# Will this change to a Trainium2 kernel pass its check?

The kernel runs 3 model parts in a row (wan, longf, mobilellm) on the 8 cores of one Trainium2 chip. It is written with Tile and Bass and kept as a source tree under src/, which a build step joins into one file. The check builds it, runs it in the instruction-level simulator with the race detector on, and compares the outputs with a reference. The source before the change passes.

## The change

~~~diff
--- a/src/wan/attention.py
+++ b/src/wan/attention.py
@@ -3,7 +3,7 @@
 from src.common.exchange import broadcast
 from src.common.lines import section
 from src.wan import config as C, memkv, mod
-HEAT = ((6, 4), (7, 4), (6, 3))
+HEAT = ((7, 0), (7, 2), (7, 3))
 REFILL = (1, "w_co0")
 def unit(kit, s, n):
     sb, (h, i) = kit.sb, divmod(n, C.TILES)
@@ -27,8 +27,11 @@
     with broadcast(kit, [mod.rows(kit, "mod_b"), *heads], kinds, patterns, late=[memkv.shared(kit)]):
         with section(kit, "wan attention") as s:
             s.claim(s.pool, sb["mod_b_row"], *(sb[f"mix{h}"] for h in range(C.HEADS)))
-            second = mod.Second(kit, s)
-            pipe = Attend(kit, s, [unit(kit, s, n) for n in range(C.HEADS * C.TILES)], "wide", lambda n: 6 + n % 2, HEAT, REFILL, step=second.step)
+            second, rest = mod.Second(kit, s), memkv.Rest(kit, s)
+            def step(n, place):
+                rest.step(n, place)
+                second.step(n, place)
+            pipe = Attend(kit, s, [unit(kit, s, n) for n in range(C.HEADS * C.TILES)], "wide", lambda n: 6 + n % 2, HEAT, REFILL, step=step)
             second.freed = pipe.freed
             pipe.run()
             s.finish(s.dve, sb["vecs"])
--- a/src/wan/memkv.py
+++ b/src/wan/memkv.py
@@ -34,17 +34,27 @@
     s.dve.after(s.act, n)
     s.dve.did(nc.vector.tensor_tensor(out=sb["mk"][:], in0=psum, in1=sb["g_ck"][:], op=ALU.mult))
     s.finish(s.dve, sb["mk"], sb["g_ck"], kit.ps[3])
-def values(kit, s, psum):
-    project(kit, s, "cv", psum)
-    s.act.after(s.pe)
-    return s.act.did(kit.nc.scalar.activation(kit.sb["memkv"][:, 3:6, :], psum.rearrange("p (a b) -> p a b", a=3), ACT.Copy))
-def turn(kit, s, psum, diag):
-    nc, sb = kit.nc, kit.sb
-    for h in range(3):
-        last = nc.tensor.matmul(psum[:, h * 128:(h + 1) * 128], lhsT=sb["mk"][:, h * 128:(h + 1) * 128], rhs=diag, start=True, stop=True)
-    s.pe.did(last)
-    s.act.after(s.pe)
-    return s.act.did(nc.scalar.activation(sb["memkv"][:, 0:3, :], psum.rearrange("p (a b) -> p a b", a=3), ACT.Copy))
+class Rest:
+    def __init__(self, kit, s):
+        self.kit, self.s = kit, s
+    def step(self, n, place):
+        kit, sb, (pe, act) = self.kit, self.kit.sb, (self.s.pe, self.s.act)
+        keys, values = kit.bank(5)[:, 0:C.G], kit.bank(4)[:, 0:C.G]
+        if (n, place) == (0, "last"):
+            for h in range(3):
+                last = kit.nc.tensor.matmul(keys[:, h * 128:(h + 1) * 128], lhsT=sb["mk"][:, h * 128:(h + 1) * 128], rhs=sb["diag_m"][:], start=True, stop=True)
+            self.turned = pe.did(last)
+            project(kit, self.s, "cv", values)
+            self.projected = pe.n
+            self.s.finish(pe, sb["mk"], sb["diag_m"], sb["x_half0"], sb["brow_g"], sb["ones_sq"])
+        if (n, place) == (1, "middle"):
+            for ready, psum, at in ((self.turned, keys, 0), (self.projected, values, 3)):
+                act.after(pe, ready)
+                act.did(kit.nc.scalar.activation(sb["memkv"][:, at:at + 3, :], psum.rearrange("p (a b) -> p a b", a=3), ACT.Copy))
+            self.emptied = act.n
+            self.s.finish(act, sb["memkv"])
+        if (n, place) == (2, "middle"):
+            pe.after(act, self.emptied)
 def shared(kit):
     flat = lambda x, dims: x[:].rearrange(f"{dims} a f -> {dims} (a f)")
     return flat(kit.sb["memkv_all"], "p r"), flat(kit.sb["memkv"], "p"), "repeat", "R p f -> S p R f"
--- a/src/wan/mod.py
+++ b/src/wan/mod.py
@@ -76,14 +76,14 @@
         self.cols, self.rows = kit.bank(6)[:, 0:24], kit.bank(7)[0:12, 0:256]
     def step(self, n, place):
         kit, sb, s = self.kit, self.kit.sb, self.s
-        if (n, place) == (0, "last"):
+        if (n, place) == (1, "middle"):
             self.summed = partial(kit, s, ["w_mod_b0", "w_mod_b1", "w_mod_b2"], lambda k, b: (k, 0, b), range(24), self.cols)
-        if (n, place) == (1, "middle"):
+        if (n, place) == (1, "last"):
             self.freed[6] = empty_cols(kit, s.dve, sb["mod_b"][:], self.cols, (s.pe, self.summed))
-        if (n, place) == (1, "last"):
+        if (n, place) == (2, "middle"):
             s.pe.after(s.dve, self.freed[6])
             self.turned = turn_cols(kit, s, sb["mod_b"][:], self.rows)
-        if (n, place) == (2, "middle"):
+        if (n, place) == (3, "middle"):
             self.freed[7] = empty_rows(kit, s.dve, sb["mod_b_row"][:], self.rows, (s.pe, self.turned))
             s.finish(s.dve, sb["mod_b"], sb["mod_b_row"])
             s.finish(s.pe, sb["cond"], sb["ident_f"])
--- a/src/wan/plan.py
+++ b/src/wan/plan.py
@@ -9,19 +9,19 @@
     ("gate_cols", [128, 24], BF, "w_o", "w_co"),
     ("mod", [128, 72], F32, "w_mod", "w_co"),
     ("mem", [128, D], BF, "w_mod", "w_qkv"), 
-    ("mk", [128, G], BF, "w_qkv", "w_qkv"), ("memkv", [128, 6, 128], BF, "w_qkv", "w_o"),
+    ("mk", [128, G], BF, "w_qkv", "w_attn"), ("memkv", [128, 6, 128], BF, "w_qkv", "w_o"),
     ("memkv_all", [128, 8, 6, 128], BF, "w_qkv", "w_cross"),
-    ("brow", [128, D], BF, "w_attn", "w_cq"), ("brow_g", [128, 768], BF, "w_mod", "w_qkv"),
+    ("brow", [128, D], BF, "w_attn", "w_cq"), ("brow_g", [128, 768], BF, "w_mod", "w_attn"),
     ("g_q", [128, G], BF, "w_mod", "w_qkv"), ("g_k", [128, G], BF, "w_mod", "w_qkv"), ("g_ck", [128, G], BF, "w_mod", "w_qkv"),
     ("g_cq", [128, D], BF, "w_attn", "w_cq"),
-    *((f"x_half{j}", [128, 2, D], BF, "w_mod", "w_q" if j else "w_qkv") for j in range(2)), *((f"ln_stat{i}", [128, 21], F32, "w_mod", "w_q") for i in range(TILES)), *((f"h_t{b}", [128, KT, 256], BF, "w_q", "w_qkv") for b in range(2)),
+    *((f"x_half{j}", [128, 2, D], BF, "w_mod", "w_q" if j else "w_attn") for j in range(2)), *((f"ln_stat{i}", [128, 21], F32, "w_mod", "w_q") for i in range(TILES)), *((f"h_t{b}", [128, KT, 256], BF, "w_q", "w_qkv") for b in range(2)),
     ("cos", [128, TILES, 64], BF, "w_mod", "w_q"), ("sin", [128, TILES, 64], BF, "w_mod", "w_q"),
     ("cos2", [128, TILES, 64, 2], BF, "w_q", "w_qkv"), ("sin2", [128, TILES, 64, 2], BF, "w_q", "w_qkv"),
     ("raw", [128, 2, G], BF, "w_q", "w_qkv"), ("rope_a", [128, 2, G], BF, "w_q", "w_qkv"), ("rope_b", [128, 2, G], BF, "w_q", "w_qkv"),
     ("rot", [128, 2, TILES, G], BF, "w_q", "w_qkv"), ("square", [128, 512], BF, "w_q", "w_cq"),
     ("ssq", [128, 9], F32, "w_q", "w_qkv"), ("sum_k_row", [4, 128], F32, "w_q", "w_qkv"), ("sum_k_rows", [32, 128], F32, "w_q", "w_qkv"), ("sum_row", [5, 128], F32, "w_qkv", "w_qkv"), ("sum_rows", [40, 128], F32, "w_qkv", "w_qkv"),
     ("rstd", [128, 9], F32, "w_qkv", "w_qkv"), ("stat", [128, 64], F32, "w_o", "w_co"),
-    ("diag_k", [128, 4, 128], BF, "w_qkv", "w_qkv"), ("diag_q", [128, 4, 128], BF, "w_qkv", "w_qkv"), ("diag4", [128, 4, 128], BF, "w_o", "w_cross"), ("diag_m", [128, 128], BF, "w_qkv", "w_qkv"),
+    ("diag_k", [128, 4, 128], BF, "w_qkv", "w_qkv"), ("diag_q", [128, 4, 128], BF, "w_qkv", "w_qkv"), ("diag4", [128, 4, 128], BF, "w_o", "w_cross"), ("diag_m", [128, 128], BF, "w_qkv", "w_attn"),
     *((f"k_{o}{h}", [128, 512], BF, "w_qkv", "w_attn") for h in range(HEADS) for o in ("own", "oth")),
     ("v_own", [128, TILES, G], BF, "w_qkv", "w_attn"), ("v_oth", [128, TILES, G], BF, "w_qkv", "w_attn"),
     *((f"q_t{h}", [128, 512], BF, "w_qkv", "w_attn") for h in range(HEADS)),
--- a/src/wan/qkv.py
+++ b/src/wan/qkv.py
@@ -183,14 +183,9 @@
             dve.did(nc.vector.tensor_scalar(out=rstd[:, 4:8], in0=rstd[:, 4:8], scalar1=C.SCALE, scalar2=None, op0=ALU.mult))
             dve.after(dve)
             ready = [diagonal(kit, s, sb["diag_q"][:, i, :], rstd[:, 4 + i:5 + i]) for i in range(C.TILES)]
-            last = diagonal(kit, s, sb["diag_m"][:], rstd[:, 8:9])
-            memkv.values(kit, s, kit.bank(6)[:, 0:C.G])
-            s.touch(act, 6)
+            diagonal(kit, s, sb["diag_m"][:], rstd[:, 8:9])
             feature_major(kit, s, QUERIES, "q_t", (3, 4, 5), sb["diag_q"], ready, (None, (act, free[2]), (act, free[3])))
-            pe.after(dve, last)
-            memkv.turn(kit, s, kit.bank(7)[:, 0:C.G], sb["diag_m"][:])
-            s.touch(act, 7)
-            s.finish(act, sb["memkv"], sb["eps6"], rstd)
+            s.finish(act, sb["eps6"], rstd)
             s.finish(dve, sb["diag_q"], sb["diag_m"], rstd)
-            s.finish(pe, sb["h_t0"], sb["h_t1"], sb["ones_sq"], sb["brow_g"], sb["x_half0"], sb["rot"], sb["sum_rows"], sb["pick"], sb["ident"], sb["mk"], sb["diag_k"], sb["diag_q"], sb["diag_m"], *kit.ps)
+            s.finish(pe, sb["h_t0"], sb["h_t1"], sb["rot"], sb["sum_rows"], sb["pick"], sb["ident"], sb["diag_k"], sb["diag_q"], *kit.ps)
 
~~~

## Review

The change moves the w_cv projection and the mk turn from the qkv section into the attention pipeline. Which accesses, banks and waits does src/wan/attention.py set around the section that the change edits?

~~~text
$ cat -n src/wan/attention.py | sed -n '1,60p'
1	from src.common.attend import Attend, Part, Unit
2	from src.common.base import ALU
3	from src.common.exchange import broadcast
4	from src.common.lines import section
5	from src.wan import config as C, memkv, mod
6	HEAT = ((6, 4), (7, 4), (6, 3))
7	REFILL = (1, "w_co0")
8	def unit(kit, s, n):
9	    sb, (h, i) = kit.sb, divmod(n, C.TILES)
10	    o = kit.bank(6 + n % 2)[:, 0:128]
11	    head = slice(h * 128, (h + 1) * 128)
12	    def store(dve):
13	        count = dve.did(dve.engine.tensor_scalar(
14	            out=sb[f"mix{h}"][:, 2 * i:2 * i + 2, :], in0=o.rearrange("p (r j) -> p r j", r=2), scalar1=sb["vecs"][:, 90 + h:91 + h], scalar2=None, op0=ALU.add))
15	        if i == C.TILES - 1:
16	            s.finish(dve, sb[f"mix{h}"])
17	        return count
18	    part = Part(
19	        q=sb[f"q_t{h}"][:, i * 128:(i + 1) * 128], keys=[sb[f"k_own{h}"][:], sb[f"k_oth{h}"][:]],
20	        values=[sb[v][:, b, head] for v in ("v_own", "v_oth") for b in range(4)], out=o,
21	    )
22	    return Unit([part], store)
23	def run(kit):
24	    sb = kit.sb
25	    heads = [(sb[f"mix_all{h}"][:], sb[f"mix{h}"][:]) for h in range(C.HEADS)]
26	    kinds, patterns = ["repeat"] + ["rearrange"] * C.HEADS, ["R p f -> S (R p) f"] + ["R p S j -> S p R j"] * C.HEADS
27	    with broadcast(kit, [mod.rows(kit, "mod_b"), *heads], kinds, patterns, late=[memkv.shared(kit)]):
28	        with section(kit, "wan attention") as s:
29	            s.claim(s.pool, sb["mod_b_row"], *(sb[f"mix{h}"] for h in range(C.HEADS)))
30	            second = mod.Second(kit, s)
31	            pipe = Attend(kit, s, [unit(kit, s, n) for n in range(C.HEADS * C.TILES)], "wide", lambda n: 6 + n % 2, HEAT, REFILL, step=second.step)
32	            second.freed = pipe.freed
33	            pipe.run()
34	            s.finish(s.dve, sb["vecs"])
35	            pipe.finish(*(sb[f"{name}{h}"] for name in ("q_t", "k_own", "k_oth") for h in range(C.HEADS)), sb["v_own"], sb["v_oth"])
~~~

The section runs C.HEADS * C.TILES units whose outputs alternate between banks 6 and 7, and the broadcast takes the memkv tensors as a late member. In which order does Attend use the score banks?

~~~text
$ cat -n src/common/attend.py | sed -n '1,80p'
1	from src.common.base import ACT, ALU, AX
2	from src.common.warm import warm
3	class Part:
4	    def __init__(self, q, keys, values, out, masks=()):
5	        self.q, self.keys, self.values, self.out, self.masks = q, keys, values, out, masks
6	        self.width = 128 * len(values)
7	class Unit:
8	    def __init__(self, parts, store, ready=None):
9	        self.parts, self.store, self.ready, at = parts, store, ready, 0
10	        for part in parts:
11	            part.at, part.cut = at, slice(at, at + part.width)
12	            at += part.width
13	        self.width = at
14	def columns_of(k):
15	    return k.shape[1] if len(k.shape) == 2 else k.shape[1] * k.shape[2]
16	class Attend:
17	    def __init__(self, kit, s, units, tag, out_bank, heat=(), refill=(None, None), banks=(0, 1, 2), step=None):
18	        wide = tag == "wide"
19	        self.banks, self.step = banks, step or (lambda n, place: None)
20	        self.back = 2 if wide else len(banks)
21	        self.refill = refill
22	        self.kit, self.s, self.units, self.wide, self.out_bank, self.heat = kit, s, units, wide, out_bank, heat
23	        self.probs, self.turns = kit.sb[f"prob_{tag}"], kit.sb[f"prob_t_{tag}"]
24	        self.scored, self.topped, self.exped, self.ready, self.turned, self.emptied, self.mixed = ({} for _ in range(7))
25	        self.freed = {}
26	    def score_banks(self, n):
27	        return (2 * (n % 2), 2 * (n % 2) + 1) if self.wide else (self.banks[n % self.back],)
28	    def scores_at(self, n):
29	        return self.kit.pair(n % 2) if self.wide else self.kit.bank(self.banks[n % self.back])
30	    def turned_at(self, n):
31	        return self.kit.pair(2) if self.wide else self.kit.bank(3 + n % 2)
32	    def scores(self, n):
33	        pe, u = self.s.pe, self.units[n]
34	        if u.ready:
35	            pe.after(*u.ready())
36	        if n >= self.back:
37	            pe.after(self.s.act, self.exped[n - self.back])
38	        for part in u.parts:
39	            if part.at:
40	                pe.after(pe, pe.did(last))
41	            p, at = self.scores_at(n)[:, part.cut], 0
42	            for k in part.keys:
43	                width = columns_of(k)
44	                masks = [(b, m) for b, m in part.masks if at <= 128 * b < at + width]
45	                last = pe.engine.matmul(p[:, at:at + width], lhsT=part.q, rhs=k, start=True, stop=not masks)
46	                for j, (b, m) in enumerate(masks):
47	                    last = pe.engine.matmul(p[:, 128 * b:128 * b + 128], lhsT=self.kit.sb["ident"][:], rhs=self.kit.sb[m][:], start=False, stop=j == len(masks) - 1)
48	                at += width
49	        self.scored[n] = pe.did(last)
50	    def columns(self, n, what, j=0, count=1):
51	        at = 6 * (n % 4) + 2 * what + j
52	        return self.kit.sb["att_stat"][:, at:at + count]
53	    def top(self, n):
54	        dve, u = self.s.dve, self.units[n]
55	        dve.after(self.s.pe, self.scored[n])
56	        if n >= 4:
57	            dve.after(self.s.act, self.exped[n - 4])
58	        p, parts = self.scores_at(n), u.parts
59	        if len(parts) == 2 and parts[0].width == parts[1].width:
60	            last = dve.engine.tensor_reduce(out=self.columns(n, 0, 0, 2), in_=p[:, 0:u.width].rearrange("p (a b) -> p a b", a=2), axis=AX.X, op=ALU.max, negate=True)
61	        else:
62	            for j, part in enumerate(parts):
63	                last = dve.engine.tensor_reduce(out=self.columns(n, 0, j), in_=p[:, part.cut], axis=AX.X, op=ALU.max, negate=True)
64	        self.topped[n] = dve.did(last)
65	        self.s.touch(dve, *self.score_banks(n))
66	    def exp(self, n):
67	        act, u = self.s.act, self.units[n]
68	        act.after(self.s.dve, self.topped[n])
69	        if n >= 3:
70	            act.after(self.s.pe, self.turned[n - 3])
71	        if n >= 4:
72	            act.after(self.s.dve, self.ready[n - 4])
73	        for j, part in enumerate(u.parts):
74	            last = act.engine.activation(self.prob(n)[:, part.cut], self.scores_at(n)[:, part.cut], ACT.Exp, bias=self.columns(n, 0, j), accum_out=self.columns(n, 1, j))
75	        self.exped[n] = act.did(last)
76	        self.s.touch(act, *self.score_banks(n))
77	    def prob(self, n):
78	        return self.probs[:, n % 3, 0:self.units[n].width]
79	    def diagonal(self, n):
80	        dve = self.s.dve
~~~

The lines before showed that src/wan/attention.py passes a step function and HEAT to Attend. What remains of Attend after its first eighty lines, in particular run and freed?

~~~text
$ cat -n src/common/attend.py | sed -n '81,160p'
81	        dve.after(self.s.act, self.exped[n])
82	        if n >= 3:
83	            dve.after(self.s.pe, self.turned[n - 3])
84	        count = len(self.units[n].parts)
85	        dve.did(dve.engine.reciprocal(out=self.columns(n, 2, 0, count), in_=self.columns(n, 1, 0, count)))
86	        dve.after(dve)
87	        for j in range(count):
88	            last = dve.engine.tensor_scalar(out=self.diag(n, j), in0=self.kit.sb["ident"][:], scalar1=self.columns(n, 2, j), scalar2=None, op0=ALU.mult)
89	        self.ready[n] = dve.did(last)
90	    def diag(self, n, j):
91	        return self.kit.sb["diag"][:, n % 3, j, :]
92	    def turn(self, n):
93	        pe, act, dve, u = self.s.pe, self.s.act, self.s.dve, self.units[n]
94	        pe.after(dve, self.ready[n])
95	        back = 1 if self.wide else 2
96	        if n >= back:
97	            for line, count in self.emptied[n - back]:
98	                pe.after(line, count)
99	        t, prob, ends = self.turned_at(n), self.prob(n), {}
100	        for j, part in enumerate(u.parts):
101	            for b in range(part.at, part.at + part.width, 128):
102	                last = pe.engine.matmul(t[:, b:b + 128], lhsT=prob[:, b:b + 128], rhs=self.diag(n, j), start=True, stop=True)
103	                if b == 384:
104	                    ends[512] = pe.did(last)
105	        ends[u.width] = self.turned[n] = ends.get(u.width) or pe.did(last)
106	        out = self.turns[:, n % 3, 0:u.width]
107	        shared = self.wide and (n % 3 == 1 or n == len(self.units) - 1)
108	        split = [(act, 0, 512), (dve, 512, 1024)] if shared else [(act, 0, u.width)]
109	        self.emptied[n] = []
110	        for line, lo, hi in split:
111	            if n >= 3:
112	                line.after(pe, self.mixed[n - 3])
113	            line.after(pe, ends[hi])
114	            copy = line.engine.activation(out[:, lo:hi], t[:, lo:hi], ACT.Copy) if line is act else line.engine.tensor_copy(out[:, lo:hi], t[:, lo:hi])
115	            self.emptied[n].append((line, line.did(copy)))
116	            self.s.touch(line, *((4 + lo // 512, 4 + (hi - 1) // 512) if self.wide else (3 + n % 2,)))
117	    def mix(self, n):
118	        pe, u = self.s.pe, self.units[n]
119	        bank = self.out_bank(n)
120	        if bank in self.freed:
121	            pe.after(self.s.dve, self.freed[bank])
122	        for line, count in self.emptied[n]:
123	            pe.after(line, count)
124	        for part in u.parts:
125	            for b, v in enumerate(part.values):
126	                at = part.at + 128 * b
127	                last = pe.engine.matmul(part.out, lhsT=v, rhs=self.turns[:, n % 3, at:at + 128], start=b == 0, stop=b == len(part.values) - 1)
128	        self.mixed[n] = pe.did(last)
129	    def store(self, n):
130	        dve, u, bank = self.s.dve, self.units[n], self.out_bank(n)
131	        if u.store:
132	            dve.after(self.s.pe, self.mixed[n])
133	            self.freed[bank] = u.store(dve)
134	            self.s.touch(dve, bank)
135	    def run(self):
136	        last = len(self.units) - 1
137	        for n in range(last + 5):
138	            for m in ([n] if self.back == 2 else [0, 1] if n == 0 else [n + 1]):
139	                if m <= last:
140	                    self.scores(m)
141	            if n == self.refill[0]:
142	                self.s.refill(self.s.pe, self.scored[n], self.refill[1])
143	            if n < len(self.heat):
144	                warm(self.kit, self.s, *self.heat[n])
145	            if 0 <= n - 1 <= last:
146	                self.exp(n - 1)
147	            if 0 <= n - 2 <= last:
148	                self.diagonal(n - 2)
149	            if 0 <= n - 4 <= last:
150	                self.store(n - 4)
151	            if n <= last:
152	                self.top(n)
153	            self.step(n, "middle")
154	            if 0 <= n - 2 <= last:
155	                self.turn(n - 2)
156	            if 0 <= n - 3 <= last:
157	                self.mix(n - 3)
158	            self.step(n, "last")
159	    def finish(self, *read):
160	        kit, s = self.kit, self.s
~~~

The step hook runs in each round after top and again after mix; the heat matmuls run before exp. The change replaces values and turn of src/wan/memkv.py by a class. What do project, the key part and shared do with banks, semaphores and tiles in that file before the change?

~~~text
$ cat -n src/wan/memkv.py | sed -n '1,60p'
1	from src.common.base import ACT, ALU
2	from src.wan import config as C
3	from src.wan.bias import bias_row
4	def feature_major(kit):
5	    return kit.sb["x_half0"][:, 0, :].rearrange("p (k f) -> p k f", f=128)
6	def project(kit, s, name, psum):
7	    mem_t = feature_major(kit)
8	    bias_row(kit, psum, f"b_{name}")
9	    for i in range(2):
10	        w = s.weights(f"w_{name}{i}")
11	        for k in range(6):
12	            last = kit.nc.tensor.matmul(psum, lhsT=mem_t[:, 6 * i + k, :], rhs=w[:, k, :], start=False, stop=i == 1 and k == 5)
13	        s.pe.did(last)
14	        s.drop(f"w_{name}{i}", hold=True)
15	def turn_memory(kit, s):
16	    nc, sb = kit.nc, kit.sb
17	    for q, bank in enumerate((4, 5, 0)):
18	        for j in range(4):
19	            k = 4 * q + j
20	            last = nc.tensor.transpose(kit.bank16(bank)[:, j * 128:(j + 1) * 128], sb["mem"][:, k * 128:(k + 1) * 128], sb["ident"][:])
21	        s.act.after(s.pe, s.pe.did(last))
22	        n = s.act.did(nc.scalar.activation(feature_major(kit)[:, 4 * q:4 * q + 4, :], kit.bank16(bank)[:, 0:512].rearrange("p (a b) -> p a b", a=4), ACT.Copy))
23	        s.touch(s.act, bank)
24	    s.finish(s.pe, sb["mem"], sb["ident"])
25	    s.finish(s.act, sb["x_half0"])
26	    return n
27	def keys(kit, s, psum):
28	    nc, sb = kit.nc, kit.sb
29	    project(kit, s, "ck", psum)
30	    s.act.after(s.pe)
31	    s.act.after(s.act)
32	    n = s.act.did(nc.scalar.activation(sb["square"][:, 0:C.G], psum, ACT.Square, accum_out=sb["ssq"][:, 8:9]))
33	    s.finish(s.act, sb["square"], sb["ssq"], kit.ps[3])
34	    s.dve.after(s.act, n)
35	    s.dve.did(nc.vector.tensor_tensor(out=sb["mk"][:], in0=psum, in1=sb["g_ck"][:], op=ALU.mult))
36	    s.finish(s.dve, sb["mk"], sb["g_ck"], kit.ps[3])
37	def values(kit, s, psum):
38	    project(kit, s, "cv", psum)
39	    s.act.after(s.pe)
40	    return s.act.did(kit.nc.scalar.activation(kit.sb["memkv"][:, 3:6, :], psum.rearrange("p (a b) -> p a b", a=3), ACT.Copy))
41	def turn(kit, s, psum, diag):
42	    nc, sb = kit.nc, kit.sb
43	    for h in range(3):
44	        last = nc.tensor.matmul(psum[:, h * 128:(h + 1) * 128], lhsT=sb["mk"][:, h * 128:(h + 1) * 128], rhs=diag, start=True, stop=True)
45	    s.pe.did(last)
46	    s.act.after(s.pe)
47	    return s.act.did(nc.scalar.activation(sb["memkv"][:, 0:3, :], psum.rearrange("p (a b) -> p a b", a=3), ACT.Copy))
48	def shared(kit):
49	    flat = lambda x, dims: x[:].rearrange(f"{dims} a f -> {dims} (a f)")
50	    return flat(kit.sb["memkv_all"], "p r"), flat(kit.sb["memkv"], "p"), "repeat", "R p f -> S p R f"
~~~

The change moves the steps of Second in src/wan/mod.py to later places. Which engines, banks and waits do partial, empty_cols, turn_cols and empty_rows use?

~~~text
$ cat -n src/wan/mod.py | sed -n '1,80p'
1	from src.common.base import ACT, ALU
2	from src.common.exchange import gather
3	from src.common.lines import section
4	from src.wan import config as C
5	def load_cond(kit, s, engine):
6	    s.load("load_l", kit.sb["cond_row"], [(kit.sb["cond_row"][:], kit.ins["wan_cond"][:, :])], engine)
7	def load_vectors(kit, s, engine):
8	    sb, ins = kit.sb, kit.ins
9	    rows, blocks = sb["vec_rows"], lambda x: x.rearrange("(a b) -> a b", b=128)
10	    s.load("load_a", rows, [
11	        (rows[0:72, :], blocks(ins["wan_b_mod"][:])), (rows[72:89, :], blocks(ins["wan_b_up"][0:2176])),
12	        (rows[89:90, :], blocks(ins["wan_b_up"][2112:2240])), (rows[90:93, :], blocks(ins["wan_b_v"][:])),
13	    ], engine)
14	def partial(kit, s, names, where, blocks, psum):
15	    views = {}
16	    for b in blocks:
17	        for k in range(3):
18	            i, j, at = where(k, b)
19	            views[i] = views.get(i) or s.weights(names[i])
20	            w = views[i][:, j, at * 128:at * 128 + 128]
21	            last = kit.nc.tensor.matmul(psum[:, b:b + 1], lhsT=w, rhs=kit.sb["cond"][:, k:k + 1], start=k == 0, stop=k == 2)
22	    n = s.pe.did(last)
23	    for name in names:
24	        s.drop(name, hold=True)
25	    return n
26	def empty_cols(kit, line, cols, psum, n):
27	    line.after(*n)
28	    return line.did(line.engine.tensor_copy(cols, psum) if line.engine is kit.nc.vector else line.engine.activation(cols, psum, ACT.Copy))
29	def turn_cols(kit, s, cols, psum):
30	    for i in range(cols.shape[1] // 12):
31	        last = kit.nc.tensor.transpose(psum[:, 128 * i:128 * i + 128], cols[:, 12 * i:12 * i + 12], kit.sb["ident_f"][:])
32	    return s.pe.did(last)
33	def empty_rows(kit, line, rows, psum, n):
34	    return empty_cols(kit, line, rows, psum.rearrange("p (a f) -> p a f", a=rows.shape[1]), n)
35	def add_up(kit, s, rows, psum):
36	    return s.pe.did(kit.nc.tensor.matmul(psum, lhsT=rows, rhs=kit.sb["halves"][:], start=True, stop=True))
37	def condition(kit, s):
38	    nc, sb, (pe, act), cond = kit.nc, kit.sb, (s.pe, s.act), kit.bank(7)[:, 0:3]
39	    for k in range(3):
40	        last = nc.tensor.matmul(cond[:, k:k + 1], lhsT=sb["cond_row"][0:1, k * 128:k * 128 + 128], rhs=sb["ones_sq"][0:1, 0:1], start=True, stop=True)
41	    act.after(pe, pe.did(last))
42	    act.did(nc.scalar.activation(sb["cond"][:], cond, ACT.Silu))
43	    s.finish(act, kit.ps[3])
44	    s.finish(pe, sb["cond_row"], sb["ones_sq"])
45	def vectors(kit, s):
46	    nc, sb, vecs = kit.nc, kit.sb, kit.bank16(6)[:, 0:93]
47	    s.dve.after(s.pe, s.pe.did(nc.tensor.transpose(vecs, sb["vec_rows"][:, :], sb["ident"][0:93, 0:93])))
48	    s.dve.did(nc.vector.tensor_copy(sb["vecs"][:], vecs))
49	    s.dve.after(s.dve)
50	    s.dve.did(nc.vector.tensor_scalar(out=sb["vecs"][:, 12:24], in0=sb["vecs"][:, 12:24], scalar1=1.0, scalar2=None, op0=ALU.add))
51	    s.finish(s.dve, sb["vecs"], kit.ps[3])
52	    s.finish(s.pe, sb["vec_rows"], sb["ident"])
53	def first(kit, s):
54	    sb, (pe, act) = kit.sb, (s.pe, s.act)
55	    cols, rows = kit.bank(5)[:, 0:12], kit.bank(4)[0:12, 0:128]
56	    pe.after(act, 1)
57	    summed = partial(kit, s, ["w_mod_a0", "w_mod_a1"], lambda k, b: (k // 2, k % 2, b), range(12), cols)
58	    pe.after(act, empty_cols(kit, act, sb["mod_a"][:], cols, (pe, summed)))
59	    empty_rows(kit, act, sb["mod_a_row"][:], rows, (pe, turn_cols(kit, s, sb["mod_a"][:], rows)))
60	    s.finish(act, sb["mod_a"], sb["mod_a_row"], kit.ps[2])
61	    s.finish(pe, sb["cond"], sb["ident_f"])
62	def rows(kit, name):
63	    flat = lambda x: x[:].rearrange("p a f -> p (a f)")
64	    return flat(kit.sb[f"{name}_rows"]), flat(kit.sb[f"{name}_row"])
65	def spread_first(kit):
66	    return gather(kit, [rows(kit, "mod_a")], "R p f -> S (R p) f")
67	def apply_first(kit, s, psum):
68	    nc, sb = kit.nc, kit.sb
69	    nc.tensor.matmul(psum, lhsT=sb["mod_a_rows"][:, 0, :], rhs=sb["halves"][:], start=True, stop=False)
70	    s.act.after(s.pe, s.pe.did(nc.tensor.matmul(psum, lhsT=sb["ident_f"][:], rhs=sb["vecs"][:, 0:24], start=False, stop=True)))
71	    s.finish(s.pe, sb["vecs"])
72	    return s.act.did(nc.scalar.activation(sb["mod"][:, 0:24], psum, ACT.Copy))
73	class Second:
74	    def __init__(self, kit, s):
75	        self.kit, self.s, self.freed = kit, s, {}
76	        self.cols, self.rows = kit.bank(6)[:, 0:24], kit.bank(7)[0:12, 0:256]
77	    def step(self, n, place):
78	        kit, sb, s = self.kit, self.kit.sb, self.s
79	        if (n, place) == (0, "last"):
80	            self.summed = partial(kit, s, ["w_mod_b0", "w_mod_b1", "w_mod_b2"], lambda k, b: (k, 0, b), range(24), self.cols)
~~~

The class Rest uses s.pe, s.act, did, after and finish of a section. How does src/common/lines.py define these?

~~~text
$ cat -n src/common/lines.py | sed -n '1,80p'
1	from contextlib import contextmanager
2	class Line:
3	    def __init__(self, engine, sem):
4	        self.engine, self.sem, self.n = engine, sem, 0
5	    def did(self, inst, by=1):
6	        inst.then_inc(self.sem, by)
7	        self.n += by
8	        return self.n
9	    def after(self, line, n=None):
10	        self.engine.wait_ge(line.sem, line.n if n is None else n)
11	class Section:
12	    def __init__(self, kit):
13	        nc, sem = kit.nc, kit.sems
14	        self.kit, self.done, self.loaded, self.read, self.groups, self.touched, self.recent = kit, {}, {}, {}, {}, {}, []
15	        self.pe, self.dve, self.act = Line(nc.tensor, sem["pe"]), Line(nc.vector, sem["dve"]), Line(nc.scalar, sem["act"])
16	        self.pool, self.sp = Line(nc.gpsimd, sem["pool"]), Line(nc.sync, sem["sp"])
17	    def finish(self, line, *tensors, n=None):
18	        self.done.setdefault((line.sem, line.n if n is None else n), []).extend(t[:] for t in tensors)
19	    def claim(self, line, *tensors):
20	        line.engine.clobber_nop([line.engine.lower_ap(t[:]) for t in tensors])
21	    def touch(self, line, *banks):
22	        for bank in banks:
23	            self.touched[line.sem, bank // 2] = line.n
24	    def load(self, group, tensor, parts, engine=None, reads=()):
25	        engine = engine or self.kit.nc.sync
26	        sem = self.kit.sems[group]
27	        entry = self.groups.setdefault(group, [sem, 0, []])
28	        for dst, src in parts:
29	            engine.dma_start(out=dst, in_=src).then_inc(sem, 16)
30	            entry[1] += 16
31	        entry[2] += [tensor, *reads]
32	    def arrived(self, line, group):
33	        line.engine.wait_ge(*self.groups[group][:2])
34	    def weights(self, name, line=None):
35	        stream = self.kit.stream
36	        slot = stream.slot(name)
37	        if slot in self.loaded:
38	            (line or self.pe).engine.wait_ge(stream.sems[slot], self.loaded[slot])
39	        return stream.get(name)
40	    def drop(self, name, line=None, n=None, hold=False):
41	        stream, line = self.kit.stream, line or self.pe
42	        self.read[stream.slot(name)] = (line, line.n if n is None else n)
43	        stream.release(name)
44	        if not hold:
45	            self.refill()
46	    def release(self, name):
47	        self.kit.stream.release(name)
48	    def refill(self, line=None, n=None, upto=None, pace=None):
49	        stream = self.kit.stream
50	        if line:
51	            self.sp.after(line, n)
52	        while (slot := stream.free(upto)) is not None:
53	            if slot in self.read:
54	                self.sp.after(*self.read[slot])
55	            if pace and len(self.recent) >= pace:
56	                self.sp.engine.wait_ge(*self.recent[-pace])
57	            self.loaded[slot] = stream.issue(self.loaded.get(slot, 0))
58	            self.recent.append((stream.sems[slot], self.loaded[slot]))
59	    def prefetch(self, count, engine=None):
60	        stream = self.kit.stream
61	        for _ in range(count):
62	            slot = stream.free(None)
63	            self.loaded[slot] = stream.issue(engine=engine)
64	    def keep(self, *names, line=None):
65	        stream, line = self.kit.stream, line or self.pe
66	        for name in names:
67	            self.read[stream.slot(name)] = (line, line.n)
68	    def close(self):
69	        stream = self.kit.stream
70	        for slot, (line, n) in self.read.items():
71	            if slot not in self.loaded:
72	                self.finish(line, stream.slots[slot], n=n)
73	        for (sem, pair), n in self.touched.items():
74	            self.done.setdefault((sem, n), []).append(self.kit.ps[pair][:])
75	        for line in (self.pe, self.dve, self.act, self.pool, self.sp):
76	            if line.n:
77	                self.done.setdefault((line.sem, line.n), [])
78	        for sem, n, tensors in self.groups.values():
79	            self.done.setdefault((sem, n), []).extend(t[:] for t in tensors)
80	        for slot, n in self.loaded.items():
~~~

The section code takes weights from kit.stream by slot, with free, issue, get and release. Which lines of src define the stream and its calls?

~~~text
$ grep -rnE 'class Stream|def (slot|free|issue|get|release|warm|bank|pair|bank16|bias_row)\b|kit\.stream|Stream\(' src
src/wan/norm.py:72:    def bank(self, b, k):
src/wan/bias.py:17:def bias_row(kit, psum, name, lo=0, n=384):
src/wan/cross.py:10:    def pair(self, g):
src/wan/qkv.py:21:            w[k // 6] = (kit.stream.get if i else s.weights)(f"w_{name}{k // 6}")
src/schedule.py:92:        kit.stream = Stream(kit, w_weights.loads(kit) + l_weights.loads(kit) + m_weights.loads(kit))
src/common/warm.py:1:def warm(kit, s, bank, count):
src/common/base.py:21:    def bank(self, b):
src/common/base.py:23:    def pair(self, p):
src/common/base.py:25:    def bank16(self, b):
src/common/lines.py:35:        stream = self.kit.stream
src/common/lines.py:41:        stream, line = self.kit.stream, line or self.pe
src/common/lines.py:46:    def release(self, name):
src/common/lines.py:47:        self.kit.stream.release(name)
src/common/lines.py:49:        stream = self.kit.stream
src/common/lines.py:60:        stream = self.kit.stream
src/common/lines.py:65:        stream, line = self.kit.stream, line or self.pe
src/common/lines.py:69:        stream = self.kit.stream
src/common/stream.py:21:class Stream:
src/common/stream.py:36:    def issue(self, count=0, engine=None):
src/common/stream.py:44:    def slot(self, name):
src/common/stream.py:46:    def free(self, upto):
src/common/stream.py:49:    def release(self, name):
src/common/stream.py:52:    def get(self, name):
src/longf/enter.py:41:        s.finish(act, kit.stream.slots[kit.stream.slot("l_o0")], sb["l_brow"], junk, total)
~~~

The change removes the value projection from the end of src/wan/qkv.py. Which instructions, banks and finishes stand in that last section before the change?

~~~text
$ cat -n src/wan/qkv.py | sed -n '125,200p'
125	                rotate(kit, s, QUERIES, i, Q_BANKS[i], "g_q", n)
126	            memkv.keys(kit, s, kit.bank(7)[:, 0:C.G])
127	            def out(j):
128	                if j == 6:
129	                    sums_out(kit, s, 4, sb["sum_row"], kit.bank(5))
130	                    s.touch(act, 5)
131	            p = kit.bank(4)[:, 0:C.G]
132	            act.after(pe, project(kit, s, "v", 0, p, step=out))
133	            act.did(nc.scalar.activation(sb["v_own"][:, 0, :], p, ACT.Copy))
134	            s.touch(act, 4)
135	            s.keep("w_v0", "w_v1")
136	            rotated_all(kit, s, "g_q")
137	            s.finish(act, sb["v_own"], sb["rstd"], sb["eps6"])
138	            s.finish(dve, sb["rstd"], sb["diag_k"], sb["ident"])
139	            s.finish(pe, sb["x_half0"], sb["sum_k_rows"], sb["pick_k"], kit.ps[3])
140	def diagonal(kit, s, out, column):
141	    return s.dve.did(kit.nc.vector.tensor_scalar(out=out, in0=kit.sb["ident"][:], scalar1=column, scalar2=None, op0=ALU.mult))
142	def feature_major(kit, s, which, name, banks, diag, ready=(), free=()):
143	    nc, sb, (pe, dve, act) = kit.nc, kit.sb, (s.pe, s.dve, s.act)
144	    for h in range(C.HEADS):
145	        p = kit.bank(banks[h])
146	        if h < len(free) and free[h]:
147	            pe.after(*free[h])
148	        for i in range(C.TILES):
149	            if h == 0 and ready:
150	                pe.after(dve, ready[i])
151	            last = nc.tensor.matmul(p[:, i * 128:(i + 1) * 128], lhsT=sb["rot"][:, which, i, h * 128:(h + 1) * 128], rhs=diag[:, i, :], start=True, stop=True)
152	        line = dve if h == 1 else act
153	        line.after(pe, pe.did(last))
154	        out = sb[f"{name}{h}"]
155	        line.did(nc.scalar.activation(out[:], p, ACT.Copy) if line is act else nc.vector.tensor_copy(out[:], p))
156	        s.touch(line, banks[h])
157	        s.finish(line, out)
158	def values(kit):
159	    nc, sb = kit.nc, kit.sb
160	    with swap(kit, [*((sb[f"k_oth{h}"][:], sb[f"k_own{h}"][:]) for h in range(C.HEADS)), (sb["v_oth"][:], sb["v_own"][:])]):
161	        with section(kit, "wan values") as s:
162	            pe, dve, act, free, rstd = s.pe, s.dve, s.act, {}, sb["rstd"]
163	            s.claim(s.pool, *(sb[f"k_own{h}"] for h in range(C.HEADS)), sb["v_own"])
164	            s.claim(dve, sb["k_own1"])
165	            s.claim(act, sb["k_own0"], sb["k_own2"])
166	            feature_major(kit, s, KEYS, "k_own", (6, 7, 0), sb["diag_k"])
167	            s.claim(dve, sb["diag_q"], sb["diag_m"], sb["q_t1"])
168	            s.claim(act, sb["q_t0"], sb["q_t2"])
169	            for i in range(1, C.TILES):
170	                p = kit.bank(4 + i % 2)[:, 0:C.G]
171	                if i == 3:
172	                    pe.after(act, free[1])
173	                act.after(pe, project(kit, s, "v", i, p))
174	                if i == 1:
175	                    s.refill(pe, upto="w_cq1")
176	                free[i] = act.did(nc.scalar.activation(sb["v_own"][:, i, :], p, ACT.Copy))
177	                s.touch(act, 4 + i % 2)
178	            s.finish(act, sb["v_own"])
179	            psum = kit.bank(1)[:, 0:5]
180	            act.after(pe, pe.did(nc.tensor.matmul(psum, lhsT=sb["sum_rows"][:], rhs=sb["pick"][:], start=True, stop=True)))
181	            dve.after(act, rsqrt(s, rstd[:, 4:9], psum, "eps6", 1.0 / C.D))
182	            s.touch(act, 1)
183	            dve.did(nc.vector.tensor_scalar(out=rstd[:, 4:8], in0=rstd[:, 4:8], scalar1=C.SCALE, scalar2=None, op0=ALU.mult))
184	            dve.after(dve)
185	            ready = [diagonal(kit, s, sb["diag_q"][:, i, :], rstd[:, 4 + i:5 + i]) for i in range(C.TILES)]
186	            last = diagonal(kit, s, sb["diag_m"][:], rstd[:, 8:9])
187	            memkv.values(kit, s, kit.bank(6)[:, 0:C.G])
188	            s.touch(act, 6)
189	            feature_major(kit, s, QUERIES, "q_t", (3, 4, 5), sb["diag_q"], ready, (None, (act, free[2]), (act, free[3])))
190	            pe.after(dve, last)
191	            memkv.turn(kit, s, kit.bank(7)[:, 0:C.G], sb["diag_m"][:])
192	            s.touch(act, 7)
193	            s.finish(act, sb["memkv"], sb["eps6"], rstd)
194	            s.finish(dve, sb["diag_q"], sb["diag_m"], rstd)
195	            s.finish(pe, sb["h_t0"], sb["h_t1"], sb["ones_sq"], sb["brow_g"], sb["x_half0"], sb["rot"], sb["sum_rows"], sb["pick"], sb["ident"], sb["mk"], sb["diag_k"], sb["diag_q"], sb["diag_m"], *kit.ps)
~~~

The old value projection and key turn end in banks 6 and 7 with an act copy into memkv inside the values section. The lines read so far use x_half0, brow_g, mk, diag_m, ones_sq and memkv. At which lines of src is each of them named?

~~~text
$ grep -rnE 'x_half|brow_g|"mk"|diag_m|ones_sq|memkv|w_cv|w_mod_b' src
src/landing.py:2:    ("memkv_all", "l_x", "m_yt", "y2_all"),
src/wan/norm.py:9:    x = kit.sb[f"x_half{piece}"]
src/wan/norm.py:16:    return kit.sb[f"x_half{i // 2}"][:, i % 2, :]
src/wan/norm.py:33:            self.s.finish(self.s.dve, self.kit.sb[f"x_half{i // 2}"])
src/wan/norm.py:99:        s.finish(s.pe, sb["x_half0"], sb["x_half1"], sb["ident"], sb["ident_f"], sb["halves"], sb["mod_a_rows"], sb["heat"])
src/wan/bias.py:5:    s.load("load_k", sb["brow_g"], [(sb["brow_g"][row:row + 1, col:col + 384], ins[f"wan_{name}"][:].unsqueeze(0)) for name, (row, col) in GROUPED.items()])
src/wan/bias.py:20:        rhs = kit.sb["brow_g"][row:row + 1, col + lo:col + lo + n]
src/wan/bias.py:24:    kit.nc.tensor.matmul(psum, lhsT=kit.sb["ones_sq"][row:row + 1, :], rhs=rhs, start=True, stop=False)
src/wan/query.py:56:    s.finish(pe, *(sb[f"x1_t{c}"] for c in range(3)), sb["brow"], sb["ones_sq"], sb["x1_b"])
src/wan/cross.py:16:            keys = sb["memkv_all"][:, 2 * (h // 3):2 * (h // 3) + 2, h % 3, :]
src/wan/cross.py:77:                last = pe.engine.matmul(o[:, j * 128:(j + 1) * 128], lhsT=sb["memkv_all"][:, 2 * (h // 3) + t, 3 + h % 3, :], rhs=sb["p2_t"][:, 2 * h + t, :], start=t == 0, stop=t == 1)
src/wan/cross.py:118:        s.finish(s.pe, sb["memkv_all"], sb["p2"], sb["p2_t"], sb["heat"], *(sb[f"q2_t{c}"] for c in range(3)), *(sb[f"cmix{c}"] for c in range(3)), *kit.ps)
src/wan/plan.py:12:    ("mk", [128, G], BF, "w_qkv", "w_qkv"), ("memkv", [128, 6, 128], BF, "w_qkv", "w_o"),
src/wan/plan.py:13:    ("memkv_all", [128, 8, 6, 128], BF, "w_qkv", "w_cross"),
src/wan/plan.py:14:    ("brow", [128, D], BF, "w_attn", "w_cq"), ("brow_g", [128, 768], BF, "w_mod", "w_qkv"),
src/wan/plan.py:17:    *((f"x_half{j}", [128, 2, D], BF, "w_mod", "w_q" if j else "w_qkv") for j in range(2)), *((f"ln_stat{i}", [128, 21], F32, "w_mod", "w_q") for i in range(TILES)), *((f"h_t{b}", [128, KT, 256], BF, "w_q", "w_qkv") for b in range(2)),
src/wan/plan.py:24:    ("diag_k", [128, 4, 128], BF, "w_qkv", "w_qkv"), ("diag_q", [128, 4, 128], BF, "w_qkv", "w_qkv"), ("diag4", [128, 4, 128], BF, "w_o", "w_cross"), ("diag_m", [128, 128], BF, "w_qkv", "w_qkv"),
src/wan/mod.py:40:        last = nc.tensor.matmul(cond[:, k:k + 1], lhsT=sb["cond_row"][0:1, k * 128:k * 128 + 128], rhs=sb["ones_sq"][0:1, 0:1], start=True, stop=True)
src/wan/mod.py:44:    s.finish(pe, sb["cond_row"], sb["ones_sq"])
src/wan/mod.py:80:            self.summed = partial(kit, s, ["w_mod_b0", "w_mod_b1", "w_mod_b2"], lambda k, b: (k, 0, b), range(24), self.cols)
src/wan/attention.py:5:from src.wan import config as C, memkv, mod
src/wan/attention.py:27:    with broadcast(kit, [mod.rows(kit, "mod_b"), *heads], kinds, patterns, late=[memkv.shared(kit)]):
src/wan/weights.py:12:    rest = [block(f"w_mod_b{k}", rows(w_mod[:, ds(kit.pid_sp % 2 * (2 * D) + 3072, 2 * D)], k, 1), (1, 2 * D)) for k in range(3)]
src/wan/memkv.py:5:    return kit.sb["x_half0"][:, 0, :].rearrange("p (k f) -> p k f", f=128)
src/wan/memkv.py:25:    s.finish(s.act, sb["x_half0"])
src/wan/memkv.py:35:    s.dve.did(nc.vector.tensor_tensor(out=sb["mk"][:], in0=psum, in1=sb["g_ck"][:], op=ALU.mult))
src/wan/memkv.py:36:    s.finish(s.dve, sb["mk"], sb["g_ck"], kit.ps[3])
src/wan/memkv.py:40:    return s.act.did(kit.nc.scalar.activation(kit.sb["memkv"][:, 3:6, :], psum.rearrange("p (a b) -> p a b", a=3), ACT.Copy))
src/wan/memkv.py:44:        last = nc.tensor.matmul(psum[:, h * 128:(h + 1) * 128], lhsT=sb["mk"][:, h * 128:(h + 1) * 128], rhs=diag, start=True, stop=True)
src/wan/memkv.py:47:    return s.act.did(nc.scalar.activation(sb["memkv"][:, 0:3, :], psum.rearrange("p (a b) -> p a b", a=3), ACT.Copy))
src/wan/memkv.py:50:    return flat(kit.sb["memkv_all"], "p r"), flat(kit.sb["memkv"], "p"), "repeat", "R p f -> S p R f"
src/wan/qkv.py:5:from src.wan import config as C, memkv, norm
src/wan/qkv.py:51:    s.finish(s.pe, sb["h_t0"], sb["h_t1"], sb["ones_sq"], sb["brow_g"])
src/wan/qkv.py:116:                    turned = memkv.turn_memory(kit, s)
src/wan/qkv.py:126:            memkv.keys(kit, s, kit.bank(7)[:, 0:C.G])
src/wan/qkv.py:139:            s.finish(pe, sb["x_half0"], sb["sum_k_rows"], sb["pick_k"], kit.ps[3])
src/wan/qkv.py:167:            s.claim(dve, sb["diag_q"], sb["diag_m"], sb["q_t1"])
src/wan/qkv.py:186:            last = diagonal(kit, s, sb["diag_m"][:], rstd[:, 8:9])
src/wan/qkv.py:187:            memkv.values(kit, s, kit.bank(6)[:, 0:C.G])
src/wan/qkv.py:191:            memkv.turn(kit, s, kit.bank(7)[:, 0:C.G], sb["diag_m"][:])
(55 lines in all)
~~~

A refill now comes before w_mod_b is released, so the number of issued weights may fall. The earlier grep placed class Stream at src/common/stream.py line 21. In what order does it issue, get and release weights, and how does free use the upto name?

~~~text
$ cat -n src/common/stream.py | sed -n '1,75p'
1	from src.common.arena import RING_SLOTS, SLOT_BYTES
2	PIECE, WHOLE = 512, None
3	LONG = 1537
4	class Load:
5	    def __init__(self, name, shape, parts, piece=PIECE):
6	        size = 2
7	        for d in shape:
8	            size *= d
9	        assert size <= SLOT_BYTES, (name, size)
10	        self.name, self.shape, self.parts, self.piece = name, shape, parts, piece
11	def pieces(dst, src, piece):
12	    n = dst.shape[-1]
13	    parts = -(-n // (piece or n))
14	    if parts == 1 or n % parts or n >= LONG:
15	        return [(dst, src)]
16	    size = n // parts
17	    at = (slice(None),) * (len(dst.shape) - 1)
18	    return [(dst[(*at, slice(i * size, (i + 1) * size))], src[(*at, slice(i * size, (i + 1) * size))]) for i in range(parts)]
19	def block(name, src, shape, piece=PIECE):
20	    return Load(name, shape, lambda view: [(view, src)], piece)
21	class Stream:
22	    def __init__(self, kit, loads):
23	        self.nc, self.slots, self.loads = kit.nc, kit.sb.ring, loads
24	        self.at = {load.name: i for i, load in enumerate(loads)}
25	        assert len(self.at) == len(loads)
26	        self.issued, self.released = 0, 0
27	        self.sems = [kit.tc.alloc_semaphore(f"slot{i}") for i in range(RING_SLOTS)]
28	    def view(self, i):
29	        load = self.loads[i]
30	        n = 1
31	        for d in load.shape:
32	            n *= d
33	        flat = self.slots[i % RING_SLOTS][:, 0:n]
34	        dims = " ".join(f"d{j}" for j in range(len(load.shape)))
35	        return flat.rearrange(f"p ({dims}) -> p {dims}", **{f"d{j}": d for j, d in enumerate(load.shape)})
36	    def issue(self, count=0, engine=None):
37	        i = self.issued
38	        load = self.loads[i]
39	        for dst, src in (piece for pair in load.parts(self.view(i)) for piece in pieces(*pair, load.piece)):
40	            (engine or self.nc.sync).dma_start(out=dst, in_=src).then_inc(self.sems[i % RING_SLOTS], 16)
41	            count += 16
42	        self.issued += 1
43	        return count
44	    def slot(self, name):
45	        return self.at[name] % RING_SLOTS
46	    def free(self, upto):
47	        ready = self.issued < min(self.at[upto] if upto else len(self.loads), self.released + RING_SLOTS)
48	        return self.issued % RING_SLOTS if ready else None
49	    def release(self, name):
50	        assert self.at[name] == self.released, (name, self.loads[self.released].name)
51	        self.released += 1
52	    def get(self, name):
53	        i = self.at[name]
54	        assert self.released <= i < self.issued, (name, i, self.released, self.issued)
55	        return self.view(i)
~~~

The grep placed w_mod_b at src/wan/weights.py line 12. In what order does that file list the weights?

~~~text
$ cat -n src/wan/weights.py | sed -n '1,50p'
1	from src.common.base import ds
2	from src.common.stream import WHOLE, Load, block
3	from src.wan.config import D, G, HALF, KT, UP_BLOCKS
4	def loads(kit):
5	    ins, out = kit.ins, []
6	    rows = lambda src, k, n: src[k * 128:(k + n) * 128].rearrange("(k p) c -> p k c", p=128)
7	    def grouped(name):
8	        w = ins[f"wan_w_{name}"]
9	        return [block(f"w_{name}{i}", rows(w, 6 * i, 6), (6, G)) for i in range(2)]
10	    w_mod = ins["wan_w_mod"]
11	    first = [block(f"w_mod_a{k // 2}", rows(w_mod[:, ds(kit.pid_act % 2 * D, D)], k, n), (n, D), WHOLE) for k, n in ((0, 2), (2, 1))]
12	    rest = [block(f"w_mod_b{k}", rows(w_mod[:, ds(kit.pid_sp % 2 * (2 * D) + 3072, 2 * D)], k, 1), (1, 2 * D)) for k in range(3)]
13	    out += first + grouped("k") + grouped("q") + grouped("ck") + grouped("v") + grouped("cv") + rest
14	    w_o = ins["wan_w_o"][:, :].rearrange("(g h p) c -> p g h c", h=3, p=128)
15	    out += [block(f"w_o{i}", w_o[:, i % 2 * 2:i % 2 * 2 + 2, i // 2, :], (2, D), WHOLE) for i in range(6)]
16	    for name in ("cq", "co"):
17	        out += [block(f"w_{name}{i}", rows(ins[f"wan_w_{name}"], 2 * i, 2), (2, D), WHOLE) for i in range(6)]
18	    for b, (c, n, per) in enumerate(UP_BLOCKS):
19	        out += [block(f"w_up{b}_{i}", rows(ins["wan_w_up"], per * i, per)[:, :, c:c + n], (per, n), WHOLE) for i in range(KT // per)]
20	    w = ins["wan_w_down"]
21	    for half in range(2):
22	        cols = slice(half * HALF, (half + 1) * HALF)
23	        out += [block(f"w_down{half}_{i}", rows(w, 4 * i, 4)[:, :, cols], (4, HALF), WHOLE) for i in range(4)]
24	        last = lambda view, cols=cols: [(view[:, 0, :], w[2048:2176, cols]), (view[64:128, 1, :], w[2176:2240, cols])]
25	        out.append(Load(f"w_down{half}_4", (2, HALF), last))
26	    assert all(isinstance(x, Load) for x in out)
27	    return out
~~~

Stream order: get asserts that a load is issued and release asserts the order; the list puts w_cv before w_mod_b before w_o. The stretched tiles add mk 768, diag_m 256, brow_g 1536 and x_half0 6144 bytes per partition during w_attn. src/common/stream.py imports RING_SLOTS from src/common/arena.py. How many ring slots are there, how are tiles placed, and when does the build refuse for lack of room?

~~~text
$ cat -n src/common/arena.py | sed -n '1,75p'
1	from src.common.base import BF, F32, U8, nbytes
2	ARENA_BYTES = 206 * 1024
3	RING_SLOTS, SLOT_BYTES = 20, 6144
4	PAD = 64
5	FAR = 5
6	REPAIRS = 100
7	def round_up(n):
8	    return (n + PAD - 1) // PAD * PAD
9	def plan(rows, stages, base):
10	    best = None
11	    for far in range(FAR, 0, -1):
12	        first = []
13	        for _ in range(REPAIRS):
14	            out = place(rows, stages, base, far, first)
15	            if not isinstance(out, str):
16	                gaps = [gap for gap, _, _, _ in out.values()]
17	                score = [gaps.count(i) for i in range(1, FAR)]
18	                best = min((score, far, out), best or (score, far, out), key=lambda x: x[:2])
19	                break
20	            first = [out, *(name for name in first if name != out)]
21	    assert best, f"{out}: no room"
22	    return {name: x[1:] for name, x in best[2].items()}
23	def place(rows, stages, base, far, urgent):
24	    at = {s: i for i, s in enumerate(stages)}
25	    size_of = lambda r: round_up(nbytes(r[1], r[2]))
26	    life = lambda r: at[r[4]] - at[r[3]] + 1
27	    rank = {name: i for i, name in enumerate(urgent)}
28	    todo = sorted(rows, key=lambda r: (life(r) < len(stages), rank.get(r[0], len(rank)), -life(r) * size_of(r), r[0]))
29	    placed, out = [], {}
30	    for name, shape, dtype, first, last in todo:
31	        lo, hi, size = at[first], at[last], round_up(nbytes(shape, dtype))
32	        assert lo <= hi and name not in out, name
33	        best = None
34	        for offset in sorted({0, *(o + s for o, s, _, _ in placed), *(o - size for o, _, _, _ in placed)}):
35	            if offset < 0 or offset + size > base:
36	                continue
37	            gap = far
38	            for o, s, a, b in placed:
39	                if o < offset + size and offset < o + s:
40	                    gap = min(gap, a - hi if a > hi else lo - b)
41	            if gap > 0 and (best is None or gap > best[0]):
42	                best = (gap, offset)
43	        if not best:
44	            return name
45	        placed.append((best[1], size, lo, hi))
46	        out[name] = (*best, shape, dtype)
47	    return out
48	class Arena:
49	    def __init__(self, ctx, nc, rows, groups, stages):
50	        region = ctx.enter_context(nc.sbuf_tensor("arena", [128, ARENA_BYTES], U8))
51	        base = nc.lookup_mloc(region).addr
52	        self.ring = [
53	            nc.alloc_sbuf_tensor_at(f"ring{i}", [128, SLOT_BYTES // 2], BF, offset=base + i * SLOT_BYTES)
54	            for i in range(RING_SLOTS)
55	        ]
56	        at, self.of, named = RING_SLOTS * SLOT_BYTES, {}, {r[0]: r for r in rows}
57	        for group in groups:
58	            size = 0
59	            for name in group:
60	                _, shape, dtype, _, _ = named.pop(name)
61	                self.of[name] = nc.alloc_sbuf_tensor_at(name, list(shape), dtype, offset=base + at)
62	                size = max(size, round_up(nbytes(shape, dtype)))
63	            at += size
64	        for name, (offset, shape, dtype) in plan(list(named.values()), stages, ARENA_BYTES - at).items():
65	            self.of[name] = nc.alloc_sbuf_tensor_at(name, list(shape), dtype, offset=base + at + offset)
66	        self.ps = [ctx.enter_context(nc.psum_tensor(f"ps{i}", [128, 1024], F32)) for i in range(4)]
67	    def __getitem__(self, name):
68	        return self.of[name]
~~~

Twenty ring slots make the refill reach w_co0 with 12 or with 15 released, since 12 plus 20 exceeds index 27. Pool claims named sources of sends in both sections, while memkv was in neither old claim. Packing stays open. Does the changed kernel pass?

## Verdict

1. The change moves the w_cv projection, the mk turn and the memkv copies from "wan values" into Attend steps 0 and 1, adds a PE wait at step 2, shifts Second later, and stretches four tiles to w_attn.
2. Banks 4 and 5: act copies them at (1, middle) after turned and projected. PE waits for emptied at (2, middle), before turn(0) (attend.py 153-155).
3. Banks 6 and 7: columns are summed at (1, middle), emptied at (1, last), and turned at (2, middle) after that wait. Heat uses bank 7 ahead of turn_cols. mix(0) at round 3 and mix(1) at round 4 wait for freed[6] and freed[7] (attend.py 120). Each wait names an instruction queued earlier, so no cycle appears.
4. Stream: releases stay in order cv, then mod_b. At the refill 12 are released; 12 + 20 = 32 exceeds w_co0 at 27, so the same loads issue. They start at 22, slots 2 to 6, apart from cv (10, 11) and mod_b (12 to 14).
5. Section edges: finishes list mk, diag_m, x_half0, brow_g, ones_sq and memkv. Before the change, too, memkv had no pool claim.
6. Memory weighs most: 768 + 256 + 1536 + 6144 = 8704 bytes more in w_attn. arena.py place puts tiles whose lives overlap on separate bytes; whether its greedy packing fits was not worked out and stays open. It likely fits.

Forecast: passes.

## The check

~~~text
tile_stack_wan_longf_mobilellm.py: 49 modules, 2753 lines
Relative error of output 0 in the simulator: 2.553e-03
Relative error of output 1 in the simulator: 5.177e-03
Relative error of output 2 in the simulator: 6.204e-03
1 passed
~~~

## What the pass rests on

The check passed, so the packing left open did fit. The PSUM reuse rests on one wait in Rest.step at (2, "middle"). Do other waits, or the race detector, settle whether turn(0) may overwrite banks 4 and 5 ahead of act's copies?

At (2, "middle") PE waits for act's count emptied, so both memkv copies out of banks 5 and 4 are finished before turn(0) overwrites these banks. turn(0) itself waits for dve's ready[0], which follows act's exp(0); the copies stand on act after exp(0), and scores(2) waits just for exp(0). The turn has no emptied entry to wait for at n = 0. Without the wait, nothing read orders PE's matmuls into pair 2 after act's reads, and the race detector should report a conflict.

~~~diff
--- a/src/wan/memkv.py
+++ b/src/wan/memkv.py
@@ -54,7 +54,7 @@
             self.emptied = act.n
             self.s.finish(act, sb["memkv"])
         if (n, place) == (2, "middle"):
-            pe.after(act, self.emptied)
+            pass
 def shared(kit):
     flat = lambda x, dims: x[:].rearrange(f"{dims} a f -> {dims} (a f)")
     return flat(kit.sb["memkv_all"], "p r"), flat(kit.sb["memkv"], "p"), "repeat", "R p f -> S p R f"
~~~

The check should fail with a PSUM bank conflict, PsumBankConflict, between act's activation reading bank 4 for memkv and a PE matmul of turn(0) writing pair 2 in "wan attention".

~~~text
tile_stack_wan_longf_mobilellm.py: 49 modules, 2753 lines
E   concourse.bass_interp.WorkerRaceCondition: Worker process crashed during simulation: 1 (exit code 1), 2 (exit code 1), 3 (exit code 1), 4 (exit code 1), 5 (exit code 1), 6 (exit code 1), 7 (exit code 1), 8 (exit code 1)
E   Worker 1 raised bass_rust.PsumBankConflict: PSUM bank conflict (core 0): PE WRITE(ps2) and the earlier Activation READ(ps2) both use PSUM bank 4, partitions 0-31, and nothing orders them: the earlier instruction is Activation instruction #63 and engine PE is only synchronized with Activation instructions through #61. Two engines may not access one 2048-byte PSUM bank within the same 32-partition quadrant at the same time, reads included and whether or not their bytes overlap (here partitions 0-127 on Activation and 0-127 on PE): the bank is one single-ported RAM per partition and the hardware does not arbitrate. On trn2 the NEFF runs to completion and NRT reports TRAINIUM_NC_ERROR_TYPE_PSUM_COLLISION (NRT_EXEC_COMPLETED_WITH_ERR, code 1004), a colliding read can return corrupted data and a colliding Activation or DVE write is mostly dropped; measured for every pairing of a PE write, an Activation read or write and a DVE read or write in one block, clean across quadrants and across banks. Order the two with a semaphore wait, or put them on different banks. (neuron-cc's scheduler f
E   Prior Instruction I-1707 : ACT Activation wait:S[pe]>=72 out=[dt.bfloat16@timed_kernel/memkv_154_set+384:[[768, 128], [1, 384]]] in=[dt.float32@ps2_set:[[1024, 128], [1, 384]], 0, 1, 0] func=ActivationFunctionType.Copy  update:S[act]++1 layer=timed_kernel
E   Current Instruction I-1800 :  PE Matmult wait:S[dve]>=99 out=[dt.float32@ps2_set:[[1024, 128], [1, 128]]] in=[dt.bfloat16@timed_kernel/diag_183_set:[[768, 128], [1, 128]], dt.bfloat16@timed_kernel/prob_wide_214_set:[[3072, 128], [1, 128]]] start_tensor_calc=True stop_tensor_calc=True tile_size=(128, 128) tile_position=(0, 0)  layer=timed_kernel
E   Prior READ AP: PhysicalAccessPattern(ap=[[1024, 128], [1, 384]], offset=0, dtype=dt.float32, dynamic_ap_info=None, memref='ps2', memsetref='ps2_set', shape_register=None, bass_ap=None)
E   Current WRITE AP: PhysicalAccessPattern(ap=[[1024, 128], [1, 128]], offset=0, dtype=dt.float32, dynamic_ap_info=None, memref='ps2', memsetref='ps2_set', shape_register=None, bass_ap=None)
E   Prior Instruction Traceback:
E     File "test_sim_stack_wan_longf_mobilellm.py", line 1161, in test_tile_stack_wan_longf_mobilellm
E       _rtest()
E     File "test_sim_stack_wan_longf_mobilellm.py", line 867, in test_tile_stack_wan_longf_mobilellm
E       _ret = tile_stack_wan_longf_mobilellm_kernel(tc, ins, outs)
E     File "src/main.py:7, in tile_stack_wan_longf_mobilellm_kernel
E       schedule__run(tc, ins, outs)
E     File "src/schedule.py:95, in schedule__run
E       schedule__wan_layer(kit, y0)
E     File "src/schedule.py:42, in schedule__wan_layer
E       wan_attention__run(kit)
E     File "src/wan/attention.py:36, in wan_attention__run
E       pipe.run()
E     File "src/common/attend.py:153, in run
E       self.step(n, "middle")
E     File "src/wan/attention.py:32, in step
E       rest.step(n, place)
E     File "src/wan/memkv.py:53, in step
E       act.did(kit.nc.scalar.activation(sb["memkv"][:, at:at + 3, :], psum.rearrange("p (a b) -> p a b", a=3), common_base__ACT.Copy))
E   Current Instruction Traceback:
E     File "test_sim_stack_wan_longf_mobilellm.py", line 1161, in test_tile_stack_wan_longf_mobilellm
E       _rtest()
E     File "test_sim_stack_wan_longf_mobilellm.py", line 867, in test_tile_stack_wan_longf_mobilellm
E       _ret = tile_stack_wan_longf_mobilellm_kernel(tc, ins, outs)
E     File "src/main.py:7, in tile_stack_wan_longf_mobilellm_kernel
E       schedule__run(tc, ins, outs)
E     File "src/schedule.py:95, in schedule__run
E       schedule__wan_layer(kit, y0)
E     File "src/schedule.py:42, in schedule__wan_layer
E       wan_attention__run(kit)
E     File "src/wan/attention.py:36, in wan_attention__run
E       pipe.run()
E     File "src/common/attend.py:155, in run
E       self.turn(n - 2)
E     File "src/common/attend.py:102, in turn
E       last = pe.engine.matmul(t[:, b:b + 128], lhsT=prob[:, b:b + 128], rhs=self.diag(n, j), start=True, stop=True)
E   (The other workers' errors are in this exception's `raised`, and on stderr.)
1 failed
~~~

## Why

The change lets src/wan/memkv.py use banks 5 and 4 (ps2) for the mk turn and the w_cv projection before Attend's turn(0) overwrites both. At (2, "middle") PE waits for emptied, act's count after both memkv copies. With pass in its place the run failed with PsumBankConflict: act's copy from bank 4 was Activation instruction 63, while PE was synchronized with Activation only through 61 when turn(0)'s matmul wrote. The runs do not isolate the shifted steps of Second, the section edges, the weight stream or the stretched tiles; the pass shows that they held together. The pattern here: the kernel held with the memkv copies reading banks 6 and 7 in "wan values", and with PE waiting for the copies out of ps2 before turn(0); it failed with that wait removed.

Read before the verdict: src/wan/attention.py:1-60, src/common/attend.py:1-80, src/common/attend.py:81-160, src/wan/memkv.py:1-60, src/wan/mod.py:1-80, src/common/lines.py:1-80, src/wan/qkv.py:125-200, src/common/stream.py:1-75, src/wan/weights.py:1-50, src/common/arena.py:1-75.
